# Will this change to a Trainium2 kernel pass its check?

The kernel runs 3 model parts in a row (gpt2xl, stablelm, starcoder3) on the 8 cores of one Trainium2 chip. It is written with Tile and Bass and kept as a source tree under src/, which a build step joins into one file. The check builds it, runs it in the instruction-level simulator with the race detector on, and compares the outputs with a reference. The source before the change passes.

## The change

~~~diff
--- a/src/schedule.py
+++ b/src/schedule.py
@@ -119,25 +119,25 @@
         m.todo.fill(s, 10)
         m.todo.flush(s)
     down2.scatter_b(m, x, 0)
-    state = {}
     with section(m, "finish_b") as s:
         turned = rotary3.key(m, s)
-        q = rotary3.query(m, s, m.bank[4], lambda: m.todo.fill(s, 2))
-        views, marks = scores3.past_scores(m, s, q, m.bank[1:3])
-        m.todo.flush(s)
+        def beside():
+            m.todo.fill(s, 2)
+            finish.run(m, s, (2, 3, 4, 5), m.bank[0:4], c1.CHUNKS)
+            m.todo.flush(s)
+        q = rotary3.query(m, s, m.bank[4], beside)
         m.act.tick(m.nc.scalar.activation(m.warm, m.minus_half, mybir.ActivationFunctionType.Exp))
         s.last(m.act, m.warm, m.minus_half)
-        new_mark = scores3.new_scores(m, s, rotary3.key_columns(m, s, m.bank[4], turned), m.bank[3])
-        state[0] = views, marks, new_mark
     down2.scatter_b(m, x, 1)
+    exchanges.gather_rest(m, x)
+    return q, turned
+def starcoder3_attend(m, x, q, turned):
+    past, new = m.bank[1:3], m.bank[3]
     with section(m, "scores3") as s:
-        finish.run(m, s, (2, 3, 4, 5), m.bank[5:8], c1.CHUNKS)
+        views, marks = scores3.past_scores(m, s, q, past)
+        new_mark = scores3.new_scores(m, s, rotary3.key_columns(m, s, m.bank[4], turned), new)
         enter3.own_columns(m, s)
         m.stream.load(s, m.bo3w, [(m.bo3w, m.ins["starcoder3_b_o"][None, :].partition_broadcast(24))])
-    return state[0]
-def starcoder3_attend(m, x, views, marks, new_mark):
-    past, new = m.bank[1:3], m.bank[3]
-    with section(m, "values3") as s:
         mark = scores3.minus_max(m, s, views, marks, new_mark, new, past, m.bank[0])
         warm.keep(m, s, m.bank[5], 3)
         marks = scores3.exponentials(m, s, views, mark, new, past)
@@ -151,11 +151,10 @@
     down2.send(m, x)
     with section(m, "output3") as s:
         m.sp.wait(output3.run(m, s, m.bank[4]))
-    exchanges.gather_rest(m, x)
+    exchanges.store_rest(m)
     output3.gather(m, x)
     down2.store(m)
     output3.store(m)
-    exchanges.store_rest(m)
 def phase(m, sems, outs, *stages):
     with exchange.opened(m, outs, sems) as cc:
         x = exchange.Phase(m, cc)
~~~

## Review

The change moves finish.run, the starcoder3 scores, gather_rest and store_rest. How does src/schedule.py order these stages around the changed lines?

~~~text
$ cat -n src/schedule.py | sed -n '85,164p'
85	def ahead(m, x):
86	    low, high = m.bank[0:4], m.bank[4:8]
87	    block(m, x, 5, high)
88	    with section(m, "ahead") as s:
89	        ready = ahead2.hidden(m, s, m.bank[0:3], lambda mark: project3.load(m, s, mark))
90	        first = ahead2.down(m, s, 0, (m.bank[3], m.bank[4]), ready)
91	        second = ahead2.down(m, s, 1, (m.bank[5], m.bank[6]), ready)
92	        first(s)
93	    enter3.gather_parts(m, x, 0)
94	    with section(m, "ahead_b") as s:
95	        second(s)
96	    enter3.gather_parts(m, x, 1)
97	    block(m, x, 2, low, lambda s: (enter3.selectors(m, s), down2.select(m, s, m.hid2, slice(64, 192))))
98	    block(m, x, 3, high)
99	    m.todo.add(hidden2.units(m, m.bank[5:8]) + down2.units(m, (m.bank[7], m.bank[5], m.bank[6])))
100	def starcoder3_enter(m, x):
101	    with section(m, "rows3") as s:
102	        mark = enter3.sums(m, s, m.bank[4])
103	        m.todo.fill(s)
104	        mark = enter3.spread(m, s, mark, m.bank[0])
105	        m.todo.fill(s)
106	        mark = enter3.centre(m, s, mark, m.bank[0])
107	        h3 = enter3.turn(m, s, mark, m.bank[1])
108	        m.todo.fill(s)
109	        project3.run(m, s, h3, m.bank[2])
110	        m.todo.flush(s)
111	        m.sp.wait(mark)
112	    exchanges.store_y0(m)
113	    project3.scatter(m, x)
114	    down2.scatter_a(m, x)
115	    block(m, x, 4, m.bank[0:4])
116	    with section(m, "backlog") as s:
117	        keys3.load(m, s, m.V3, "v_past")
118	        weights(m, s, [(m.wo3, "starcoder3_w_o")])
119	        m.todo.fill(s, 10)
120	        m.todo.flush(s)
121	    down2.scatter_b(m, x, 0)
122	    state = {}
123	    with section(m, "finish_b") as s:
124	        turned = rotary3.key(m, s)
125	        q = rotary3.query(m, s, m.bank[4], lambda: m.todo.fill(s, 2))
126	        views, marks = scores3.past_scores(m, s, q, m.bank[1:3])
127	        m.todo.flush(s)
128	        m.act.tick(m.nc.scalar.activation(m.warm, m.minus_half, mybir.ActivationFunctionType.Exp))
129	        s.last(m.act, m.warm, m.minus_half)
130	        new_mark = scores3.new_scores(m, s, rotary3.key_columns(m, s, m.bank[4], turned), m.bank[3])
131	        state[0] = views, marks, new_mark
132	    down2.scatter_b(m, x, 1)
133	    with section(m, "scores3") as s:
134	        finish.run(m, s, (2, 3, 4, 5), m.bank[5:8], c1.CHUNKS)
135	        enter3.own_columns(m, s)
136	        m.stream.load(s, m.bo3w, [(m.bo3w, m.ins["starcoder3_b_o"][None, :].partition_broadcast(24))])
137	    return state[0]
138	def starcoder3_attend(m, x, views, marks, new_mark):
139	    past, new = m.bank[1:3], m.bank[3]
140	    with section(m, "values3") as s:
141	        mark = scores3.minus_max(m, s, views, marks, new_mark, new, past, m.bank[0])
142	        warm.keep(m, s, m.bank[5], 3)
143	        marks = scores3.exponentials(m, s, views, mark, new, past)
144	        warm.keep(m, s, m.bank[5], 2)
145	        values3.run(m, s, marks, m.bank[4], m.bank[0])
146	    values3.gather(m, x)
147	def starcoder3_leave(m, x):
148	    with section(m, "finish2") as s:
149	        down2.finish(m, s, m.bank[0])
150	        warm.keep(m, s, m.bank[5], 8)
151	    down2.send(m, x)
152	    with section(m, "output3") as s:
153	        m.sp.wait(output3.run(m, s, m.bank[4]))
154	    exchanges.gather_rest(m, x)
155	    output3.gather(m, x)
156	    down2.store(m)
157	    output3.store(m)
158	    exchanges.store_rest(m)
159	def phase(m, sems, outs, *stages):
160	    with exchange.opened(m, outs, sems) as cc:
161	        x = exchange.Phase(m, cc)
162	        for stage in stages:
163	            stage(m, x)
164	        assert x.used == sems, x.used
~~~

The lines of src/schedule.py showed the stage order and that gather_rest and store_rest stand apart in starcoder3_leave. Where over src are gather_rest, store_rest, finish.run, starcoder3_enter and starcoder3_attend defined or called?

~~~text
$ grep -rnE 'gather_rest|store_rest|finish\.run|starcoder3_|def (run|query|key|key_columns|past_scores|new_scores|own_columns)\(' src
src/main.py:14:        "starcoder3_w_q": (None, ALL), "starcoder3_b_q": (ALL,), "starcoder3_w_k": (None, ALL), "starcoder3_b_k": (ALL,),
src/main.py:15:        "starcoder3_w_v": (None, ALL), "starcoder3_b_v": (ALL,), "starcoder3_w_o": (None, ALL), "starcoder3_b_o": (ALL,),
src/main.py:16:        "starcoder3_k_past": (ALL, None, None, None), "starcoder3_v_past": (ALL, None, None, None),
src/main.py:18:def tile_stack_gpt2xl_stablelm_starcoder3_kernel(tc, ins, outs):
src/starcoder3/output.py:3:def run(m, s, bank):
src/starcoder3/values.py:5:def run(m, s, marks, total, mix):
src/starcoder3/project.py:4:    short = [m.ins["starcoder3_" + n].rearrange("(g p j) n -> p g (j n)", g=6, j=4) for n in ("w_k", "w_v")]
src/starcoder3/project.py:6:    w_q = m.ins["starcoder3_w_q"].rearrange("(g p j) n -> p g j n", g=6, j=4)
src/starcoder3/project.py:9:    wide = lambda name: m.ins["starcoder3_" + name][None, :].partition_broadcast(24)
src/starcoder3/project.py:18:def run(m, s, ready, bank):
src/starcoder3/enter.py:51:def own_columns(m, s):
src/starcoder3/scores.py:7:def past_scores(m, s, ready, past):
src/starcoder3/scores.py:21:def new_scores(m, s, ready, new):
src/starcoder3/rotary.py:14:def query(m, s, bank, beside=lambda: None):
src/starcoder3/rotary.py:28:def key(m, s):
src/starcoder3/rotary.py:33:def key_columns(m, s, bank, ready):
src/starcoder3/keys.py:4:    src = m.ins["starcoder3_" + name].rearrange("t g (p j) e -> p g t (j e)", j=c.NJ)
src/schedule.py:77:        mark = finish.run(m, s, (0, 1), low, c2.STATS, enter2.statistics(m, s))
src/schedule.py:100:def starcoder3_enter(m, x):
src/schedule.py:118:        weights(m, s, [(m.wo3, "starcoder3_w_o")])
src/schedule.py:134:        finish.run(m, s, (2, 3, 4, 5), m.bank[5:8], c1.CHUNKS)
src/schedule.py:136:        m.stream.load(s, m.bo3w, [(m.bo3w, m.ins["starcoder3_b_o"][None, :].partition_broadcast(24))])
src/schedule.py:138:def starcoder3_attend(m, x, views, marks, new_mark):
src/schedule.py:147:def starcoder3_leave(m, x):
src/schedule.py:154:    exchanges.gather_rest(m, x)
src/schedule.py:158:    exchanges.store_rest(m)
src/schedule.py:165:def run(m):
src/schedule.py:177:          ahead, lambda m, x: starcoder3_attend(m, x, *starcoder3_enter(m, x)), starcoder3_leave)
src/gpt2xl/down.py:3:def run(m, s, b, banks):
src/gpt2xl/norm2.py:7:def run(m, s, stats_mark, banks):
src/gpt2xl/front.py:11:def run(m):
src/gpt2xl/exchanges.py:18:def gather_rest(m, x):
src/gpt2xl/exchanges.py:20:def store_rest(m):
src/gpt2xl/vectors.py:26:    parts = [(m.stage3[6 * n:6 * n + 6, :], i["starcoder3_" + name].rearrange("(g c) -> g c", c=512)) for n, name in enumerate(("g_a", "b_a"))]
src/gpt2xl/vectors.py:29:        m.stream.load(s, dst, [(dst, i["starcoder3_" + name][0:1, :].to_broadcast([72, 64]))])
src/gpt2xl/up.py:16:def run(m, s, half, banks, groups, after_first=None):
src/gpt2xl/finish.py:6:def run(m, s, blocks, banks, chunks, after=None):
~~~

finish.run is defined at src/gpt2xl/finish.py line 6 and called at schedule lines 77 and 134. Which tiles and banks does finish.run read and write, and on which engines?

~~~text
$ cat -n src/gpt2xl/finish.py | sed -n '1,60p'
1	from concourse import mybir
2	from src.common import gemm
3	from src.common.consts import rows_of
4	from src.gpt2xl import config as c
5	ALU = mybir.AluOpType
6	def run(m, s, blocks, banks, chunks, after=None):
7	    lo, n = 16 * c.place(blocks[0]), 16 * len(blocks)
8	    for i in range(0, len(chunks), 2):
9	        pair, use = chunks[i:i + 2], [banks[(i + g) % len(banks)] for g in range(2)]
10	        chains = [[(rows_of(m, 16 * j, n), m.recv[b][:, a:a + size]) for j, b in enumerate(blocks)] for a, size in pair]
11	        outs, read = gemm.beside(m, s, n, 512, use, chains)
12	        for g, (a, size) in enumerate(pair):
13	            m.dve.wait(read)
14	            out, x = m.y0[lo:lo + n, a:a + size], m.xres[lo:lo + n, a:a + size]
15	            mark = m.dve.tick(m.nc.vector.tensor_tensor(out, x, outs[g][:, 0:size], ALU.add))
16	            use[g].freed = (mark,)
17	            s.last(m.dve, use[g].f32, m.xres, m.y0)
18	            if after:
19	                mark = after(i + g, a, size, mark)
20	    return mark
~~~

The definitions of gather_rest and store_rest stand at src/gpt2xl/exchanges.py lines 18 and 20. What buffers do they and the other exchanges in this file use?

~~~text
$ cat -n src/gpt2xl/exchanges.py | sed -n '1,40p'
1	from src.gpt2xl import config as c
2	def scatter_mix(m, x, half):
3	    for blocks in ((0, 2), (2, 3)) if not half else ((0, 3),):
4	        lo = 16 * c.place(3 * half + blocks[0])
5	        hi = lo + 16 * (blocks[1] - blocks[0])
6	        x.scatter("R (S a) i f -> S (i a) R f", (m.mixown[lo:hi, :, :], m.mix[half][:, blocks[0]:blocks[1], :]))
7	def gather_h2(m, x):
8	    for dst, src in zip(m.h2T, (m.h2own[:, 1, 0:c.CUT], m.h2own[:, 1, c.CUT:], m.h2own[:, 0])):
9	        x.gather("R p f -> S p R f", (dst.rearrange("p r k t -> p r (k t)"), src.rearrange("p k t -> p (k t)")))
10	def scatter_part(m, x, b):
11	    x.scatter("R (S a) n -> S (R a) n", (m.recv[b], m.part[b % 2]))
12	def send_y0(m, x):
13	    x.to_rank0(m.y0all, m.y0[64:96, :])
14	def store_y0(m):
15	    for b in range(2):
16	        m.nc.sync.dma_start(m.outs[0][128 * b:128 * b + 128, :].rearrange("(r a) n -> r a n", r=8), m.y0all[:, 16 * b:16 * b + 16, :],
17	                            cond=m.pid == 0, max_dma_last_dim=1600)
18	def gather_rest(m, x):
19	    x.gather("R (i a) n -> S (i R a) n", (m.y0rest, m.y0[0:64, :]), i=4)
20	def store_rest(m):
21	    m.nc.sync.dma_start(m.outs[0][256:768, :], m.y0rest, cond=m.pid == 0, max_dma_last_dim=1600)
~~~

The schedule lines call section, the todo list and many modules by name alone. What files make up src, so that these can be found?

~~~text
$ wc -l src/*
    1 src/NAME
    1 src/__init__.py
  206 src/build.py
    1 src/common/__init__.py
   36 src/common/arena.py
   15 src/common/backlog.py
   41 src/common/consts.py
   32 src/common/exchange.py
   42 src/common/flip.py
   48 src/common/gemm.py
   48 src/common/lines.py
   38 src/common/norm.py
   21 src/common/stream.py
   20 src/common/tables.py
    7 src/common/warm.py
    1 src/gpt2xl/__init__.py
   29 src/gpt2xl/attention.py
   17 src/gpt2xl/config.py
   17 src/gpt2xl/down.py
   21 src/gpt2xl/exchanges.py
   20 src/gpt2xl/finish.py
   64 src/gpt2xl/front.py
   90 src/gpt2xl/head24.py
   34 src/gpt2xl/loads.py
   21 src/gpt2xl/norm1.py
   24 src/gpt2xl/norm2.py
   35 src/gpt2xl/pads.py
   61 src/gpt2xl/plan.py
   35 src/gpt2xl/project.py
   35 src/gpt2xl/qkv.py
   81 src/gpt2xl/scores.py
   34 src/gpt2xl/up.py
   35 src/gpt2xl/vectors.py
   30 src/main.py
  177 src/schedule.py
    1 src/stablelm/__init__.py
   40 src/stablelm/ahead.py
   12 src/stablelm/config.py
   55 src/stablelm/down.py
   39 src/stablelm/enter.py
   34 src/stablelm/hidden.py
   24 src/stablelm/plan.py
    1 src/starcoder3/__init__.py
   11 src/starcoder3/config.py
   30 src/starcoder3/constants.py
   72 src/starcoder3/enter.py
   17 src/starcoder3/keys.py
   17 src/starcoder3/output.py
   59 src/starcoder3/plan.py
   24 src/starcoder3/project.py
   43 src/starcoder3/rotary.py
   65 src/starcoder3/scores.py
   26 src/starcoder3/values.py
 1988 total
~~~

The finish.run lines use s.last, mark and wait on engine lines. How do the classes of src/common/lines.py define section, last, tick, wait and mark, and what orders one section after another?

~~~text
$ cat -n src/common/lines.py | sed -n '1,48p'
1	from contextlib import contextmanager
2	class Line:
3	    def __init__(self, m, name, engine, step=1):
4	        self.name, self.e, self.sem, self.step = name, engine, m.tc.alloc_semaphore("line_" + name), step
5	        self.n, self.seen, self.part = 0, {}, None
6	    def tick(self, inst):
7	        inst.then_inc(self.sem, self.step)
8	        self.n += self.step
9	        return self, self.n, self.part
10	    def wait(self, *marks):
11	        for mark in marks:
12	            if mark is None or mark[2] != self.part or self.seen.get(mark[0].name, 0) >= mark[1]:
13	                continue
14	            self.seen[mark[0].name] = mark[1]
15	            self.e.wait_ge(mark[0].sem, mark[1])
16	    def mark(self):
17	        return self, self.n, self.part
18	    def settle(self):
19	        self.wait(self.mark())
20	class Section:
21	    def __init__(self, m, serial):
22	        self.m, self.ends, self.serial = m, {}, serial
23	    def last(self, line, *tensors):
24	        for t in tensors:
25	            name = t.tensor.name
26	            self.ends.setdefault(name, [self.m.arena.whole[name], {}])[1][line.name] = (line, line.n)
27	    def fill(self, done):
28	        for t, by in self.ends.values():
29	            for line, n in by.values():
30	                done.setdefault((line.sem, n), []).append(t)
31	        for line in self.m.lines:
32	            if line.n:
33	                done.setdefault((line.sem, line.n), [])
34	@contextmanager
35	def section(m, name):
36	    done, s = {}, Section(m, m.sections)
37	    m.sections += 1
38	    for line in m.lines:
39	        line.n, line.seen, line.part = 0, {}, s.serial
40	    with m.tc.tile_critical(name=name, done=done):
41	        yield s
42	        s.fill(done)
43	def make(m):
44	    nc = m.nc
45	    m.sections = 0
46	    m.pe, m.act, m.dve, m.pool, m.sp = (
47	        Line(m, n, e) for n, e in (("pe", nc.tensor), ("act", nc.scalar), ("dve", nc.vector), ("pool", nc.gpsimd), ("sp", nc.sync)))
48	    m.lines = [m.pe, m.act, m.dve, m.pool, m.sp]
~~~

The lines of lines.py show that Line.wait drops marks of another section, so cross-section order rests on tile_critical and the listed last users. The change passes a larger function as beside to rotary3.query. Where inside src/starcoder3/rotary.py does query call beside, which engine marks stand across that call, and what does it do with m.bank[4]?

~~~text
$ cat -n src/starcoder3/rotary.py | sed -n '1,43p'
1	from concourse import mybir
2	ALU = mybir.AluOpType
3	def turned(m, s, line, out, src, n, tmps, *ready):
4	    v, h = line.e, src.shape[1]
5	    t1, t2 = (t[0:n, 0:h * 128].rearrange("p (h b e) -> p h b e", h=h, b=2) for t in tmps)
6	    line.wait(*ready)
7	    v.tensor_tensor(t1, src, m.cosb[0:n, :].unsqueeze(1).unsqueeze(2).to_broadcast([n, h, 2, 64]), ALU.mult)
8	    for b in range(2):
9	        mark = line.tick(v.tensor_tensor(t2[:, :, b, :], src[:, :, 1 - b, :], m.ss[0:n, b, :].unsqueeze(1).to_broadcast([n, h, 64]), ALU.mult))
10	    line.wait(mark)
11	    mark = line.tick(v.tensor_tensor(out, t1, t2, ALU.add))
12	    s.last(line, out, src, m.cosb, m.ss, *tmps)
13	    return mark
14	def query(m, s, bank, beside=lambda: None):
15	    halves = lambda t: t.rearrange("p (h b e) -> p h b e", h=1, b=2)
16	    q = turned(m, s, m.dve, halves(m.qr), halves(m.q72), 72, m.turn[0:2])
17	    beside()
18	    tp = bank.bf16[:, 0:72]
19	    m.pe.wait(q, *bank.freed)
20	    m.dve.wait(m.pe.tick(m.nc.tensor.transpose(tp, m.qr, m.ident[0:72, 0:72])))
21	    s.last(m.pe, m.qr, m.ident, bank.f32)
22	    for g in range(2):
23	        dst = m.qT3.rearrange("p (g t r h) -> p g t r h", g=2, t=3, r=4)[:, g]
24	        mark = m.dve.tick(m.nc.vector.tensor_copy(dst, tp[:, 36 * g:36 * g + 36].rearrange("p (r t h) -> p t r h", r=4, t=3)))
25	    bank.freed = (mark,)
26	    s.last(m.dve, m.qT3, bank.f32)
27	    return mark
28	def key(m, s):
29	    halves = lambda t: t.rearrange("p (h b e) -> p h b e", h=2, b=2)
30	    m.pool.tick(m.nc.gpsimd.tensor_copy(m.vnb, m.vn))
31	    s.last(m.pool, m.vnb, m.vn)
32	    return turned(m, s, m.pool, halves(m.kr), halves(m.kn), 3, m.turn[2:4])
33	def key_columns(m, s, bank, ready):
34	    tp = bank.bf16
35	    m.pe.wait(ready, *bank.freed)
36	    for g in range(2):
37	        inst = m.nc.tensor.transpose(tp[:, 4 * g:4 * g + 3], m.kr[:, 128 * g:128 * g + 128], m.ident[0:3, 0:3])
38	    m.act.wait(m.pe.tick(inst))
39	    s.last(m.pe, m.kr, m.ident, bank.f32)
40	    mark = m.act.tick(m.nc.scalar.copy(m.kT3, tp[:, 0:8].rearrange("p (g t) -> p g t", g=2)[:, :, 0:3]))
41	    bank.freed = (mark,)
42	    s.last(m.act, m.kT3, bank.f32)
43	    return mark
~~~

Hazards now named: own_columns, bo3w and values merged into one section; a lost wait on q or turned; bank reuse beside todo. Where does src/starcoder3/plan.py place bo3w, P3, kT3, KT3, V3, turn and the other tiles of this phase?

~~~text
$ cat -n src/starcoder3/plan.py | sed -n '1,59p'
1	from src.common.arena import BF16, F32
2	from src.starcoder3 import config as c
3	def place(m):
4	    p = m.arena.place
5	    m.KT3 = p("KT3", "A", 24576, [128, c.PAIRS, c.NJ, 128])
6	    m.Kn = p("Kn", "E", 0, [128, c.PAIRS, c.NJ, 128])
7	    m.V3 = p("V3", "B", 3584, [128, c.PAIRS, c.NJ, 128])
8	    m.w3 = p("w3", "B", 0, [128, c.KT, 448])
9	    m.w3s = p("w3s", "E", 13312, [128, 2, c.KT, 32])
10	    m.b3w = p("b3w", "E", 13312, [24, 448])
11	    m.p16 = p("p16", "D", 12800, [128, c.DIN])
12	    m.p8 = p("p8", "D", 16896, [128, c.DIN // 2])
13	    m.wo3 = p("wo3", "B", 21504, [128, c.KT, 384])
14	    m.gb3 = p("gb3", "K", 1408, [128, 12, 4])
15	    m.stage3 = p("stage3", "H", 1024, [12, 512])
16	    m.pick8 = p("pick8", "K", 3808, [128, 48])
17	    enter(m, p)
18	    attention(m, p)
19	def enter(m, p):
20	    m.x3w = m.nc.dram_tensor("x3w", [c.T, c.D], BF16)[:, :]
21	    m.arena.whole[m.x3w.tensor.name] = m.x3w
22	    m.x3 = p("x3", "D", 12800, [128, 512])
23	    m.xhat3 = p("xhat3", "D", 13824, [128, 512])
24	    m.gained3 = p("gained3", "D", 14848, [128, c.KT, 24], F32)
25	    m.h3T = p("h3T", "D", 17152, [128, c.KT, 24])
26	    m.spread = [p("spread0", "G", 13952, [128, 2, 128], F32), p("spread1", "D", 18944, [128, 2, 128], F32)]
27	    m.st3 = p("st3", "K", 1952, [128, 6], F32)
28	    m.mv3 = p("mv3", "K", 2272, [128, 4], F32)
29	    m.q3 = p("q3", "B", 0, [24, 448], F32)
30	    m.q3low = p("q3low", "B", 1792, [24, 448], F32)
31	def attention(m, p):
32	    m.q72 = p("q72", "F", 16768, [72, 128], F32)
33	    m.kn = p("kn", "F", 17280, [3, 256], F32)
34	    m.vn = p("vn", "F", 18304, [3, 256], F32)
35	    m.mixall = p("mixall", "B", 41504, [128, 8, 72])
36	    m.turn = [p(f"turn{i}", "D", 13824 + 512 * i, [72, 128], F32) for i in range(2)]
37	    m.turn += [p(f"turn{i}", "D", 12800 + i * 1024, [3, 256], F32) for i in (2, 3)]
38	    m.qr = p("qr", "D", 16896, [72, 128])
39	    m.kr = p("kr", "D", 17152, [3, 256])
40	    m.vnb = p("vnb", "D", 17664, [3, 256])
41	    m.kT3 = p("kT3", "D", 18176, [128, 2, 3])
42	    m.qT3 = p("qT3", "D", 18208, [128, 72])
43	    m.mx3 = [p(f"mx3{i}", "D", 18368 + 160 * i, [128, 72]) for i in range(3)]
44	    m.P3 = p("P3", "G", 0, [128, c.NJ, c.NS])
45	    m.pnew = p("pnew", "G", 1600, [3, 72])
46	    m.mixT3 = p("mixT3", "G", 1760, [128, 72])
47	    m.rs = p("rs", "G", 1920, [128, 72], F32)
48	    m.snb = p("snb", "G", 2208, [3, 72])
49	    m.diag = p("diag", "G", 2368, [72, 72])
50	    m.neg72 = p("neg72", "G", 2528, [72, 1], F32)
51	    m.y3low = p("y3low", "H", 3712, [24, 384], F32)
52	    m.y3 = p("y3", "C", 4096, [24, 384])
53	    m.x3own = p("x3own", "C", 4864, [24, 384])
54	    m.bo3w = p("bo3w", "C", 5632, [24, 384])
55	    m.mixc = p("mixc", "C", 6400, [128, 24, 24])
56	    m.cosb = p("cosb", "K", 3040, [72, 64])
57	    m.sinb = p("sinb", "K", 3168, [72, 64])
58	    m.ss = p("ss", "K", 3296, [72, 2, 64], F32)
59	    m.mask3 = p("mask3", "K", 3904, [3, 2, 3, 12])
~~~

schedule line 99 builds todo from down2.units, and line 149 calls down2.finish. Which tiles and banks do the units, scatter_a, scatter_b, finish, send and store in src/stablelm/down.py use?

~~~text
$ cat -n src/stablelm/down.py | sed -n '1,55p'
1	from functools import partial
2	import ml_dtypes
3	import numpy as np
4	from concourse import bass, mybir
5	from src.common import flip, gemm
6	from src.common.consts import rows_of
7	from src.stablelm import config as c
8	ALU = mybir.AluOpType
9	OWN = slice(64, 96)
10	def load_selectors(m, s):
11	    table = np.zeros((8, 32, c.NA + c.NB), np.float32)
12	    for r in range(8):
13	        for a in range(16):
14	            table[r, a, 16 * r + a if r < 4 else 64 + 16 * r + a] = 1
15	            if r < 4:
16	                table[r, 16 + a, 64 + 16 * r + a] = 1
17	    t = m.nc.inline_tensor(table.astype(ml_dtypes.bfloat16), "t_selectors")
18	    m.stream.load(s, m.sel, [(m.sel[OWN, :], t[bass.ds(m.pid, 1)].rearrange("r p n -> (r p) n"))])
19	def residual(m, s, ready):
20	    m.pool.wait(ready)
21	    m.pool.tick(m.nc.gpsimd.tensor_copy(m.wd2[OWN, 5, 0:c.DIN], m.y0[OWN, :]))
22	    m.pool.tick(m.nc.gpsimd.tensor_copy(m.wd2[OWN, 5, c.DIN:c.D], m.y0[OWN, 0:c.D - c.DIN]))
23	    s.last(m.pool, m.wd2, m.y0)
24	def select(m, s, hid, cols):
25	    mark = m.pool.tick(m.nc.gpsimd.tensor_copy(hid[OWN, 5, :], m.sel[OWN, cols]))
26	    s.last(m.pool, hid, m.sel)
27	    return mark
28	def chunk(m, n, bank, s):
29	    m.todo.flush(s)
30	    a, ps = 512 * n, bank.f32[:, 0:512]
31	    pairs = [(m.hid2[0:c.drows(f), f, :], m.wd2[0:c.drows(f), f, a:a + 512]) for f in range(c.FT)]
32	    mark = gemm.chain(m, s, ps, bank, pairs, later={4: m.silu_free[0], 5: m.silu_free[1]})
33	    return lambda s: flip.copied(m, s, (m.dve, m.act)[n % 2], m.part2[n // 2][:, a % 1024:a % 1024 + 512], ps, mark, bank)
34	def units(m, banks):
35	    return [partial(chunk, m, n, banks[n % len(banks)]) for n in range(4)]
36	def scatter_a(m, x):
37	    x.scatter("R (S a) n -> S (R a) n", *((m.recvA[:, 1024 * n:1024 * n + 1024], m.partA[n]) for n in range(2)))
38	def scatter_b(m, x, n):
39	    x.scatter("R (S a) n -> S (R a) n", (m.recvB[:, 1024 * n:1024 * n + 1024], m.part2[n]))
40	def finish(m, s, bank):
41	    m.pe.wait(*bank.freed)
42	    for k, (lhsT, src) in enumerate(((m.pick8[0:64, 16:48], m.recvA), (rows_of(m, 8, 32), m.recvB))):
43	        for g in range(4):
44	            inst = m.nc.tensor.matmul(bank.f32[32 * g:32 * g + 32, :], lhsT, src[:, 512 * g:512 * g + 512], start=not k, stop=k == 1,
45	                                      tile_position=(0, 32 * g))
46	    mark = m.pe.tick(inst)
47	    s.last(m.pe, m.pick, m.pick8, m.recvA, m.recvB, bank.f32)
48	    marks = [flip.copied(m, s, (m.dve, m.act)[g % 2], m.y1[:, 512 * g:512 * g + 512], bank.f32[32 * g:32 * g + 24, :], mark, bank)
49	             for g in range(4)]
50	    bank.freed = tuple(marks)
51	def send(m, x):
52	    x.gather("R a n -> S (R a) n", (m.y1a, m.y1[0:8, :]), (m.y1b, m.y1[8:24, :]))
53	def store(m):
54	    for to, src in ((0, m.y1a), (64, m.y1b[64:128, :]), (128, m.y1b[0:64, :])):
55	        m.nc.sync.dma_start(m.outs[1][to:to + 64, :], src, cond=m.pid == 0, max_dma_last_dim=2048)
~~~

down.py shows todo units on hid2, wd2, part2. Where does src/stablelm/plan.py place part2, hid2, wd2, recvA, recvB and y1, and what shares their bytes?

~~~text
$ cat -n src/stablelm/plan.py | sed -n '1,24p'
1	from src.common.arena import F32
2	from src.stablelm import config as c
3	def place(m):
4	    p = m.arena.place
5	    m.wg = p("wg", "C", 0, [128, c.KT, 640])
6	    m.wu = p("wu", "C", 20480, [128, c.KT, 640])
7	    m.wgu = p("wgu", "C", 40960, [128, c.KT, 128])
8	    m.wd2 = p("wd2", "A", 0, [128, c.FT, c.D])
9	    m.sel = p("sel", "G", 14976, [96, c.NA + c.NB])
10	    m.xhatl = p("xhatl", "E", 8192, [96, c.D])
11	    m.gained = p("gained", "E", 12288, [128, 256], F32)
12	    m.h1own = [p(f"h1own{j}", "G", 13952 + 512 * j, [128, c.KT, 16]) for j in range(2)]
13	    m.h1T = p("h1T", "E", 0, [128, 16, 256])
14	    m.siluA = p("siluA", "G", 5376, [128, c.FT, c.NA], F32)
15	    m.hidA = p("hidA", "F", 11136, [128, c.FT, c.NA])
16	    m.partA = [p(f"partA{n}", "F", 2048 * n, [64, c.D // 2]) for n in range(2)]
17	    m.recvA = p("recvA", "F", 12672, [64, c.D])
18	    m.hid2 = p("hid2", "G", 5376, [128, c.FT, c.NB])
19	    m.silu = [p(f"silu{i}", "G", 6912 + 512 * i, [128, c.NB], F32) for i in range(2)]
20	    m.part2 = [p(f"part2{n}", "G", 2048 * n, [128, 1024]) for n in range(2)]
21	    m.recvB = p("recvB", "E", 8192, [128, c.D])
22	    m.y1 = p("y1own", "C", 0, [24, c.D])
23	    m.st2 = p("st2", "K", 1824, [96, 5, 6], F32)
24	    m.mv2 = p("mv2", "K", 2272, [96, 4], F32)
~~~

Zone G holds P3, rs, snb and diag over part2, which scatter_b sends. What do the docs say about tile_critical, the done argument, and remote sends?

~~~text
$ grep -rnE 'tile_critical|wait_inc|remote_dma_broadcast|shared_outs|entry_barrier' docs
(library or docs, not printed)
~~~

The grep in docs pointed to 02-tile.md: lines 118 to 140 for critical sections, line 87 for writes by other cores, and lines 328 to 329 for wait_inc. For which engine and at what point does a section with done wait for earlier work, and what do listed tiles give to later users?

~~~text
$ cat -n docs/trainium-docs/programming-models/02-tile.md | sed -n '114,165p'
(library or docs, not printed)
~~~

The docs (02-tile.md lines 153 and 154) said that, with done, where the ordering is split between Tile and the kernel (line 149), Tile makes a body instruction wait for what was done earlier with the tensors it uses, and makes subsequent code wait for a listed tile's value where that code depends on how the body used the tile. Two tensors that alloc_sbuf_tensor_at placed on shared bytes under different names count as aliases: at the edges of a body and in code that is in no body, accesses to them are ordered like overlapping accesses to one tensor. Does the check on the changed kernel agree that it passes?

## Verdict

1. The change runs finish.run on banks 0 to 3 inside rotary3.query, moves the scores into the attention section, and calls gather_rest, which sends rows 0 to 63 of y0 into y0rest, before it.
2. finish_b banks: finish.run takes banks 0 to 3 in pairs (finish.py line 9); hidden2 and down2 units use banks 5 to 7 (schedule line 99), query bank 4.
3. q and turned cross sections, so lines.py line 12 drops their waits. Tile orders them instead through the listed qT3 and kr (rotary.py lines 12, 26).
4. Merged section: x3 lies at D 12800 to 13824; mx3 starts at D 18368, kT3 at D 18176; x3own and bo3w lie in C, P3 in G. No overlap was found.
5. P3, rs, snb and diag lie over part2, which scatter_b sends (down.py line 39). Documentation (02-tile.md line 154) says that, with done, tensors placed by alloc_sbuf_tensor_at on shared bytes under different names are ordered at section edges like overlapping accesses to one tensor; the lib code of the send's completion was not read, so this weighs most, likely safe.
6. gather_rest reads y0 (exchanges.py line 19), listed on DVE (finish.py line 17). Every core likely issues the same order, so no cycle is seen.

Forecast: passes.

## The check

~~~text
tile_stack_gpt2xl_stablelm_starcoder3.py: 46 modules, 1823 lines
Relative error of output 0 in the simulator: 3.959e-03
Relative error of output 1 in the simulator: 5.808e-03
Relative error of output 2 in the simulator: 6.412e-03
1 passed
~~~

## What the pass rests on

The check agreed: 1 passed, with errors of 3.959e-03, 5.808e-03 and 6.412e-03. Before the change past_scores and minus_max stood in two sections, so the marks on scores.py line 37 were dropped by lines.py line 12; now they share a section, where the kernel orders its own instructions. Does the kernel fail when line 37 is taken away?

Line 37 of src/starcoder3/scores.py makes DVE wait for the PE marks of past_scores before it reduces banks 1 and 2 in minus_max. Those matmuls and reductions now share the section scores3, where Tile adds no waits between body instructions. Without the wait, DVE should start its tensor_reduce while PE is still writing the scores of the past keys, since the kernel's own lines give DVE no other wait on PE in this section before it. The race detector should report PE writes against a DVE read of bank 1 or bank 2.

~~~diff
--- a/src/starcoder3/scores.py
+++ b/src/starcoder3/scores.py
@@ -34,7 +34,6 @@
     snb = m.act.tick(nc.scalar.copy(m.snb, new.f32[0:3, 0:72]))
     s.last(m.act, m.snb, new.f32)
     for i in range(2):
-        m.dve.wait(marks[i])
         mark = m.dve.tick(v.tensor_reduce(m.mx3[i], views[i].rearrange("p j n -> p n j"), AX.X, ALU.max))
     m.dve.wait(mark)
     mark = m.dve.tick(v.tensor_tensor(m.mx3[2], m.mx3[0], m.mx3[1], ALU.max))
~~~

Data race: the build likely succeeds, and the simulator likely stops with RaceCondition between a PE matmul of past_scores and the DVE tensor_reduce of minus_max on bank 1 or bank 2.

~~~text
tile_stack_gpt2xl_stablelm_starcoder3.py: 46 modules, 1822 lines
E   concourse.bass_interp.WorkerRaceCondition: Worker process crashed during simulation: 4 (exit code 1), 5 (exit code 1)
E   Worker 4 raised bass_rust.PsumBankConflict: PSUM bank conflict (core 3): DVE READ(bank1) and the earlier PE WRITE(bank1) both use PSUM bank 1, partitions 0-31, and nothing orders them: the earlier instruction is PE instruction #1483 and engine DVE is only synchronized with PE instructions through #1445. Two engines may not access one 2048-byte PSUM bank within the same 32-partition quadrant at the same time, reads included and whether or not their bytes overlap (here partitions 0-127 on PE and 0-127 on DVE): the bank is one single-ported RAM per partition and the hardware does not arbitrate. On trn2 the NEFF runs to completion and NRT reports TRAINIUM_NC_ERROR_TYPE_PSUM_COLLISION (NRT_EXEC_COMPLETED_WITH_ERR, code 1004), a colliding read can return corrupted data and a colliding Activation or DVE write is mostly dropped; measured for every pairing of a PE write, an Activation read or write and a DVE read or write in one block, clean across quadrants and across banks. Order the two with a semaphore wait, or put them on different banks. (neuron-cc's scheduler fences such pairs, in 
E   Prior Instruction I-3498 :  PE Matmult out=[dt.float32@bank1_set+444:[[512, 128], [1, 12]]] in=[dt.bfloat16@timed_kernel/qT3_250_set+12:[[72, 128], [1, 12]], dt.bfloat16@timed_kernel/KT3_216_set+2176:[[8448, 128], [1, 128]]] start_tensor_calc=False stop_tensor_calc=False tile_size=(128, 128) tile_position=(0, 0)  layer=timed_kernel
E   Current Instruction I-3546 : DVE TensorReduce wait:S[line_pe]>=205 out=[dt.bfloat16@timed_kernel/mx30_251_set:[[72, 128], [1, 72]]] in=[dt.float32@bank1_set:[[512, 128], [1, 72], [72, 7]]] op=AluOpType.max axis=AxisListType.X  update:S[line_dve]++1 layer=timed_kernel
E   Prior WRITE AP: PhysicalAccessPattern(ap=[[512, 128], [1, 12]], offset=444, dtype=dt.float32, dynamic_ap_info=None, memref='bank1', memsetref='bank1_set', shape_register=None, bass_ap=None)
E   Current READ AP: PhysicalAccessPattern(ap=[[512, 128], [1, 72], [72, 7]], offset=0, dtype=dt.float32, dynamic_ap_info=None, memref='bank1', memsetref='bank1_set', shape_register=None, bass_ap=None)
E   Prior Instruction Traceback:
E     File "test_sim_stack_gpt2xl_stablelm_starcoder3.py", line 1161, in test_tile_stack_gpt2xl_stablelm_starcoder3
E       _rtest()
E     File "test_sim_stack_gpt2xl_stablelm_starcoder3.py", line 867, in test_tile_stack_gpt2xl_stablelm_starcoder3
E       _ret = tile_stack_gpt2xl_stablelm_starcoder3_kernel(tc, ins, outs)
E     File "src/main.py:30, in tile_stack_gpt2xl_stablelm_starcoder3_kernel
E       schedule__run(m)
E     File "src/schedule.py:175, in schedule__run
E       schedule__phase(m, 15, [*m.recv[2:6], m.p16, m.p8, m.q72, m.kn, m.vn, m.mixall, m.recvA, m.recvB, m.y0rest, m.y1a, m.y1b, m.y2],
E     File "src/schedule.py:162, in schedule__phase
E       stage(m, x)
E     File "src/schedule.py:176, in <lambda>
E       schedule__ahead, lambda m, x: schedule__starcoder3_attend(m, x, *schedule__starcoder3_enter(m, x)), schedule__starcoder3_leave)
E     File "src/schedule.py:137, in schedule__starcoder3_attend
E       views, marks = starcoder3_scores__past_scores(m, s, q, past)
E     File "src/starcoder3/scores.py:15, in starcoder3_scores__past_scores
E       inst = m.nc.tensor.matmul(view[:, j, 12 * a:12 * a + 12], m.KT3[:, a, 7 * i + j, :], m.qT3[:, 12 * a:12 * a + 12],
E   Current Instruction Traceback:
E     File "test_sim_stack_gpt2xl_stablelm_starcoder3.py", line 1161, in test_tile_stack_gpt2xl_stablelm_starcoder3
E       _rtest()
E     File "test_sim_stack_gpt2xl_stablelm_starcoder3.py", line 867, in test_tile_stack_gpt2xl_stablelm_starcoder3
E       _ret = tile_stack_gpt2xl_stablelm_starcoder3_kernel(tc, ins, outs)
E     File "src/main.py:30, in tile_stack_gpt2xl_stablelm_starcoder3_kernel
E       schedule__run(m)
E     File "src/schedule.py:175, in schedule__run
E       schedule__phase(m, 15, [*m.recv[2:6], m.p16, m.p8, m.q72, m.kn, m.vn, m.mixall, m.recvA, m.recvB, m.y0rest, m.y1a, m.y1b, m.y2],
E     File "src/schedule.py:162, in schedule__phase
E       stage(m, x)
E     File "src/schedule.py:176, in <lambda>
E       schedule__ahead, lambda m, x: schedule__starcoder3_attend(m, x, *schedule__starcoder3_enter(m, x)), schedule__starcoder3_leave)
E     File "src/schedule.py:141, in schedule__starcoder3_attend
E       mark = starcoder3_scores__minus_max(m, s, views, marks, new_mark, new, past, m.bank[0])
E     File "src/starcoder3/scores.py:37, in starcoder3_scores__minus_max
E       mark = m.dve.tick(v.tensor_reduce(m.mx3[i], views[i].rearrange("p j n -> p n j"), starcoder3_scores__AX.X, starcoder3_scores__ALU.max))
E   (The other workers' errors are in this exception's `raised`, and on stderr.)
1 failed
~~~

## Why

The change puts past_scores and minus_max into one section, scores3. Line.wait in src/common/lines.py therefore no longer drops the marks at line 37 of src/starcoder3/scores.py, and DVE waits there for the PE matmuls on banks 1 and 2. 02-tile.md states that Tile puts no waits between the instructions of a tile_critical body. With only line 37 removed the run failed: worker 4 raised PsumBankConflict for a DVE TensorReduce of minus_max reading bank1 after a PE matmul of past_scores, with nothing ordering them. The runs do not isolate the moved finish.run, the earlier gather_rest, or the order of part2 against P3.

With both functions in one section the check passed with line 37 and failed without it; with them in two sections, where lines.py dropped that wait, it passed too.

Read before the verdict: src/schedule.py:85-164, src/gpt2xl/finish.py:1-60, src/gpt2xl/exchanges.py:1-40, src/common/lines.py:1-48, src/starcoder3/rotary.py:1-43, src/starcoder3/plan.py:1-59, src/stablelm/down.py:1-55, src/stablelm/plan.py:1-24, docs/trainium-docs/programming-models/02-tile.md:114-165.
